# Will this change to a Trainium2 kernel pass its check?

The kernel runs 3 model parts in a row (falcon, hunyuan, whisper) on the 8 cores of one Trainium2 chip. It is written with Tile and Bass and kept as a source tree under src/, which a build step joins into one file. The check builds it, runs it in the instruction-level simulator with the race detector on, and compares the outputs with a reference. The source before the change passes.

## The change

~~~diff
--- a/src/hunyuan/ahead.py
+++ b/src/hunyuan/ahead.py
@@ -91,7 +91,7 @@
         k.stream.section("text", [plan_text(k)])
     last, ops = f.stored[2][1], {}
     for name, size, emit, free in (
-        ("small", 0.6, small, [f.down_pe[3, 2]]), ("text", 1.2, text, []), ("w_o", 4.0, w_o, []),
+        ("small", 0.6, small, [f.down_pe[3, 2]]), ("text", 2.6, text, []), ("w_o", 4.0, w_o, []),
         ("own_rows", 0.3, lambda: load_own_rows(k, k.nc.sync), [settled]),
         ("w_cq", 4.0, w_cq, [*turned, f.down_pe[3, 0]]),
     ):
--- a/src/hunyuan/plan.py
+++ b/src/hunyuan/plan.py
@@ -95,24 +95,22 @@
     turn_mix2(k, 0, 5)
     cross_values(k, 2, pt[2])
     pt.append(cross_turn(k, 3, p[3]))
+    part345 = k.keep("part345", [128, 33])
+    mod_matvec(k, wm345, k.cols, part345[:])
+    k.exchange.broadcast(k.m345[:], part345[:], repeat="R p t -> S p R t")
     accs = [k.bank("coacc", [128, 4, OWN], F32) for _ in range(3)]
     co_part(k, accs, 0, 5)
     cross_values(k, 3, pt[3])
     turn_mix2(k, 5, 8)
-    part345 = k.keep("part345", [128, 33])
-    mod_matvec(k, wm345, k.cols, part345[:])
-    k.exchange.broadcast(k.m345[:], part345[:], repeat="R p t -> S p R t")
     co_part(k, accs, 5, 8)
     turn_mix2(k, 8, KT)
     warm_pe(k, 1, 4)
+    mod_finish(k, k.m345[:, :, 0:2 * KT], k.modT[:, KT:3 * KT], k.vecT[:, KT:3 * KT])
+    prepare_up(k, 0, 3)
     co_part(k, accs, 8, KT)
-    mod_finish(k, k.m345[:, :, 2 * KT:3 * KT], k.modT[:, 3 * KT:4 * KT], k.vecT[:, 3 * KT:4 * KT])
-    split_gate(k)
 def ffn_up(k, load_next):
     nc = k.nc
     centre(k)
-    for g in (0, 4, 8):
-        gate_rows(k, g)
     for k0, k1 in ((0, 3), (3, KT)):
         k.exchange.broadcast(k.cAll[0][:, :, k0:k1, :], k.cT[:, 0, k0:k1, :], repeat="R p m t -> S p R m t")
     deviation(k)
@@ -122,8 +120,11 @@
     k.stream.after_arrival("w_down", k.wdn.loads(), k.rall[:])
     nc.scalar.preload_act_table(ACTF.Gelu_apprx_tanh)
     alloc_ffn(k)
-    mod_finish(k, k.m345[:, :, 0:2 * KT], k.modT[:, KT:3 * KT], k.vecT[:, KT:3 * KT])
-    prepare_up(k, 0, KT)
+    prepare_up(k, 3, KT)
+    mod_finish(k, k.m345[:, :, 2 * KT:3 * KT], k.modT[:, 3 * KT:4 * KT], k.vecT[:, 3 * KT:4 * KT])
+    split_gate(k)
+    for g in (0, 4, 8):
+        gate_rows(k, g)
     own_gate(k)
     load_next()
     up_first(k, {4: lambda: residual_rows(k)})
--- a/src/whisper/loads.py
+++ b/src/whisper/loads.py
@@ -27,6 +27,7 @@
     k.stream.section("whisper", [vectors(k), w_qkv, mem(0) + k.w_ck.loads(), mem(1, 2)])
 def load_rest(k):
     k.stream.section("whisper_rest", k.rest)
+    k.first += [tile[:] for tile in (k.w_oO, *k.mem[1:])]
 def vectors(k):
     rows = [
         ("rowsA", D, ("g_a", "b_a")), ("rowsB", D, ("g_c", "b_c", "g_m", "b_m")),
~~~

## Review

What do the lines of src/hunyuan/plan.py that stand before the moved calls do?

~~~text
$ cat -n src/hunyuan/plan.py | sed -n '1,80p'
1	from src.common.base import ACTF, ALU, BF, F32, block
2	from src.common.evacuate import spread
3	from src.common.exchange import Block
4	from src.common.handover import Rows
5	from src.common.weights import Weight, rows_apart
6	from src.hunyuan.attention import self_attention
7	from src.hunyuan.config import D, E, H, HALF, HID, HT, KT, M_TXT, NT, OWN, SL
8	from src.hunyuan.context import warm_pe
9	from src.hunyuan.cross import (
10	    alloc_cross, co_part, cq_group, cq_norm, cross_scores, cross_turn, cross_values, text_share, turn_mix2,
11	)
12	from src.hunyuan.ffn import alloc_ffn, prepare_up, up_first, up_second
13	from src.hunyuan.mod import mod_finish, mod_matvec, plan_wmod
14	from src.hunyuan.norm2 import centre, deviation, gate_rows, own_gate, residual_rows, split_gate
15	from src.hunyuan.oproj import o_group, residual_base, square, turn_mix
16	from src.hunyuan.qkv import plan_wqkv
17	from src.hunyuan.vectors import plan_early_vectors, turn_vectors
18	def plan_first(k):
19	    k.wm01, plan_m01 = plan_wmod(k, "wmod01", 0, 22 * 128, pieces=2)
20	    vectors = plan_early_vectors(k)
21	    plan = [vectors[0:2], plan_m01[0:1], plan_m01[1:2], plan_m01[2:], vectors[2:], plan_wqkv(k)]
22	    return 3.0, lambda: k.stream.section("hunyuan", plan)
23	def take_rows(k, outbuf, stored):
24	    k.x = [outbuf[t // 2].view(D, 4 * (t % 2), 4) for t in range(NT)]
25	    k.x_stored = stored
26	def to_self_attention(k):
27	    nc = k.nc
28	    k.Kall = k.keep("Kall", [128, 8, 2, M_TXT], BF, "early")
29	    k.Vall = k.keep("Vall", [128, 8, 2, 2, E + 1], BF, "early")
30	    k.mixg = [k.keep(f"mixg{hf}", [HALF, 8, SL], BF, "early") for hf in range(2)]
31	    k.m2, k.m345 = (k.keep(f"mall{n}", [128, 8, n]) for n in (11, 33))
32	    k.exchange.open(Block([k.m2, k.Kall, k.Vall, *k.mixg], 5))
33	    k.cols = [block(j) for j in range(33)]
34	    part2 = k.keep("part2", [128, 11])
35	    def second():
36	        mod_matvec(k, k.wm2, k.cols[0:KT], part2[:])
37	        k.exchange.broadcast(k.m2[:], part2[:], repeat="R p t -> S p R t")
38	        text_share(k)
39	    self_attention(k, second, lambda: turn_vectors(k))
40	def load_w_co(k, store):
41	    k.stream.after_arrival("w_co", [], k.mixg[1][:])
42	    store()
43	    k.wco = square(k, "w_co", rows_apart)
44	    k.stream.section("w_co", [k.wco.loads()])
45	def to_x1(k):
46	    nc = k.nc
47	    nc.scalar.preload_act_table_set("natural_log_exp_and_others")
48	    k.xpT = k.keep("xpT", [128, KT, OWN])
49	    k.x1T = k.keep("x1T", [128, KT, OWN], F32, "early")
50	    k.x1b = k.keep("x1b", [128, KT, OWN], BF, "early")
51	    k.mixT = k.keep("mixT", [128, KT, OWN], BF, "early")
52	    k.u = k.ring("u", [128, 4, OWN], F32, 2, "early")
53	    mod_finish(k, k.m2[:], k.modT[:, 0:KT], k.vecT[:, 0:KT])
54	    residual_base(k)
55	    turn_mix(k, 0)
56	    warm_pe(k, 3, 7)
57	    turn_mix(k, 1)
58	    for g in range(0, KT, 4):
59	        o_group(k, g)
60	def to_x2(k):
61	    nc = k.nc
62	    k.rstd = k.keep("rstd", [128, OWN])
63	    k.qc = k.at("qc", [E, H, OWN], BF)
64	    k.cT = k.at("cT", [128, 2, KT, HALF], BF)
65	    k.x2rows = k.at("x2rows", [OWN, D], BF)
66	    k.rall = k.at("rall", [128, 8, OWN], F32)
67	    k.x2tok = k.at("x2tok", [128, NT, SL], BF)
68	    k.cAll = [k.at("cAll", [128, 8, KT, HALF], BF, plus=8448 * hf) for hf in range(2)]
69	    k.exchange.open(Block([k.m345, *k.cAll, k.rall, k.x2tok], 6))
70	    k.x2T = k.xpT
71	    alloc_cross(k)
72	    q2 = [cq_group(k, 0)]
73	    b0 = k.vcol["b_co"]
74	    nc.vector.tensor_tensor(k.x1T[:], k.x1T[:], spread(k.vecT[:, b0:b0 + KT], OWN), ALU.add)
75	    q2.append(cq_group(k, 1))
76	    cq_norm(k, 0, q2[0])
77	    q2.append(cq_group(k, 2))
78	    cq_norm(k, 1, q2[1])
79	    p, pt = [cross_scores(k, 0)], []
80	    q2.append(cq_group(k, 3))
~~~

The lines showed to_x2 opens a Block of m345, cAll, rall and x2tok on line 69 before the cross part. What do the remaining lines of src/hunyuan/plan.py do around the moved calls, and what follows in ffn_up?

~~~text
$ cat -n src/hunyuan/plan.py | sed -n '80,135p'
80	    q2.append(cq_group(k, 3))
81	    cq_norm(k, 2, q2[2])
82	    p.append(cross_scores(k, 1))
83	    pt.append(cross_turn(k, 0, p[0]))
84	    wm345, plan_m345 = plan_wmod(k, "wmod345", 33 * 128, 33 * 128)
85	    k.wup = Weight(k, "w_up", rows_apart(k.ins["w_up"]), KT, HID, 3)
86	    k.stream.after_arrival("wm345", [*plan_m345, *k.wup.loads()], k.Vall[:])
87	    p.append(cross_scores(k, 2))
88	    cross_values(k, 0, pt[0])
89	    cq_norm(k, 3, q2[3])
90	    pt.append(cross_turn(k, 1, p[1]))
91	    p.append(cross_scores(k, 3))
92	    cross_values(k, 1, pt[1])
93	    pt.append(cross_turn(k, 2, p[2]))
94	    warm_pe(k, 2, 2)
95	    turn_mix2(k, 0, 5)
96	    cross_values(k, 2, pt[2])
97	    pt.append(cross_turn(k, 3, p[3]))
98	    accs = [k.bank("coacc", [128, 4, OWN], F32) for _ in range(3)]
99	    co_part(k, accs, 0, 5)
100	    cross_values(k, 3, pt[3])
101	    turn_mix2(k, 5, 8)
102	    part345 = k.keep("part345", [128, 33])
103	    mod_matvec(k, wm345, k.cols, part345[:])
104	    k.exchange.broadcast(k.m345[:], part345[:], repeat="R p t -> S p R t")
105	    co_part(k, accs, 5, 8)
106	    turn_mix2(k, 8, KT)
107	    warm_pe(k, 1, 4)
108	    co_part(k, accs, 8, KT)
109	    mod_finish(k, k.m345[:, :, 2 * KT:3 * KT], k.modT[:, 3 * KT:4 * KT], k.vecT[:, 3 * KT:4 * KT])
110	    split_gate(k)
111	def ffn_up(k, load_next):
112	    nc = k.nc
113	    centre(k)
114	    for g in (0, 4, 8):
115	        gate_rows(k, g)
116	    for k0, k1 in ((0, 3), (3, KT)):
117	        k.exchange.broadcast(k.cAll[0][:, :, k0:k1, :], k.cT[:, 0, k0:k1, :], repeat="R p m t -> S p R m t")
118	    deviation(k)
119	    k.exchange.broadcast(k.rall[:], k.rstd[:], repeat="R p t -> S p R t")
120	    k.exchange.broadcast(k.cAll[1][:], k.cT[:, 1, :, :], repeat="R p m t -> S p R m t")
121	    k.wdn = Weight(k, "w_down", rows_apart(k.ins["w_down"]), HT, D, 2)
122	    k.stream.after_arrival("w_down", k.wdn.loads(), k.rall[:])
123	    nc.scalar.preload_act_table(ACTF.Gelu_apprx_tanh)
124	    alloc_ffn(k)
125	    mod_finish(k, k.m345[:, :, 0:2 * KT], k.modT[:, KT:3 * KT], k.vecT[:, KT:3 * KT])
126	    prepare_up(k, 0, KT)
127	    own_gate(k)
128	    load_next()
129	    up_first(k, {4: lambda: residual_rows(k)})
130	    for ht in range(HT):
131	        up_second(k, ht)
132	def down_tiles(k):
133	    k.recv = [k.at("recv", [128, 8, SL], BF, plus=2816 * i) for i in range(NT)]
134	    k.outg = [Rows(k.at("outg", [128, 8, SL], BF, plus=2816 * i)) for i in range(NT)]
135	    return [*k.recv, *k.outg]
~~~

The change splits prepare_up into a call (0, 3) before centre and a call (3, KT) after alloc_ffn. What do prepare_up, alloc_ffn and up_first read and allocate in src/hunyuan/ffn.py?

~~~text
$ cat -n src/hunyuan/ffn.py | sed -n '1,80p'
1	from src.common.base import ALU, AXX, BF, ENG, F32, block
2	from src.common.evacuate import ACT, copy, gelu, hi_lo
3	from src.common.ordering import scoped
4	from src.common.tensor import accumulate
5	from src.common.topology import arms
6	from src.hunyuan.config import D, HALF, HT, KT, NT, SL
7	def alloc_ffn(k):
8	    k.hid = k.at("hid", [128, HT, NT, 128], BF)
9	    k.u3 = k.ring("u3", [128, 8, HALF], F32, 3)
10	    k.t4 = k.ring("t4", [128, 4, SL], F32, 2)
11	    k.o = k.ring("o", [128, SL], BF, NT)
12	@scoped
13	def prepare_up(k, k0, k1):
14	    nc = k.nc
15	    if k0 == 0:
16	        s3 = k.s3 = k.keep("s3", [128, KT, 2], BF)
17	        hi_lo(nc, s3[:, :, 0], s3[:, :, 1], k.modT[:, KT:2 * KT])
18	        k.bps = k.bank("bps", [128, HT, 2], F32)
19	        k.bup = k.keep("bup", [128, HT])
20	    for kt in range(k0, k1):
21	        w, s, last = k.wup.row(kt), k.s3[:, kt, :], kt == KT - 1
22	        accumulate(nc, [(k.bps[:, ht, :], w[:, block(ht)], s, ht == 0 and kt == 0, last) for ht in range(HT)])
23	        nc.vector.tensor_scalar(k.wup.row(kt), k.wup.row(kt), k.modT[:, 2 * KT + kt:2 * KT + kt + 1], None, ALU.mult)
24	    if k1 == KT:
25	        nc.vector.tensor_reduce(k.bup[:], k.bps[:], AXX, ALU.add)
26	        nc.vector.tensor_tensor(k.bup[:], k.bup[:], k.vecT[:, k.vcol["b_up"]:k.vcol["b_up"] + HT], ALU.add)
27	def up_matmul(k, up, hf, ht, kts=None):
28	    k.wup.stationary(k.nc, up[:], lambda kt: k.cAll[hf][:, :, kt, :], block(ht), kts)
29	def up_finish(k, up, hf, ht):
30	    nc = k.nc
31	    u = k.u3.next()
32	    nc.vector.tensor_tensor(u[:], up[:], k.rall[:, :, HALF * hf:HALF * hf + HALF], ALU.mult)
33	    dst = k.hid[:, ht, 3 * hf:3 * hf + 3, :].rearrange("p i (r j) -> p r i j", r=8)
34	    gelu(nc, dst, u[:].rearrange("p r (i j) -> p r i j", j=16), k.bup[:, ht:ht + 1])
35	@scoped
36	def up_first(k, meanwhile):
37	    ups = [k.bank("up", [128, 8, HALF], F32) for ht in range(HT)]
38	    for kt in range(KT):
39	        for ht in range(HT):
40	            up_matmul(k, ups[ht], 0, ht, [kt])
41	        if kt in meanwhile:
42	            meanwhile[kt]()
43	    for ht in range(HT):
44	        up_finish(k, ups[ht], 0, ht)
45	@scoped
46	def up_second(k, ht):
47	    up = k.bank("up", [128, 8, HALF], F32)
48	    up_matmul(k, up, 1, ht)
49	    up_finish(k, up, 1, ht)
50	class Down:
51	    def __init__(self, k):
52	        self.k, self.parts = k, {}
53	        self.units = {f"D{tt}{c}": (lambda tt=tt, c=c: self.chunk(tt, c)) for tt in range(NT) for c in range(3)}
54	    def chunk(self, tt, c):
55	        k, nc = self.k, self.k.nc
56	        if c == 0:
57	            at = ("part", 2816 * tt) if tt < 3 else ("recv", 2816 * (tt - 3))
58	            self.parts[tt] = k.at(at[0], [128, D], BF, "part", plus=at[1])
59	        part, cols = self.parts[tt], slice(512 * c, min(512 * c + 512, D))
60	        d = k.bank("dn", [128, 512], F32)[:, 0:cols.stop - cols.start]
61	        k.wdn.moving(nc, d, lambda ht: k.hid[:, ht, tt, :], cols)
62	        def out():
63	            copy(nc, ACT, part[:, cols], d)
64	            if cols.stop == D:
65	                how = dict(rearrange="R p (S n) -> S p R n", sizes={"n": SL})
66	                k.exchange.broadcast(k.recv[tt][:], part[:], "down", **how)
67	        return out
68	    def tile(self, tt):
69	        with self.k.nc.named_scope(f"down_tile{tt}"):
70	            for c in range(3):
71	                self.chunk(tt, c)()
72	    def finish(self, tt):
73	        k, nc = self.k, self.k.nc
74	        with nc.named_scope(f"down_finish{tt}"):
75	            r, o, t4 = k.recv[tt], k.o.next(), k.t4.next()
76	            nc.vector.tensor_tensor(t4[:], r[:, 0:4, :], r[:, 4:8, :], ALU.add)
77	            nc.vector.tensor_tensor(t4[:, 0:2, :], t4[:, 0:2, :], t4[:, 2:4, :], ALU.add)
78	            nc.vector.tensor_tensor(t4[:, 0, :], t4[:, 0, :], t4[:, 1, :], ALU.add)
79	            nc.vector.tensor_tensor(t4[:, 1, :], t4[:, 0, :], k.gsl[:], ALU.mult)
80	            nc.vector.tensor_tensor(o[:], t4[:, 1, :], k.x2tok[:, tt, :], ALU.add)
~~~

The change appends w_oO and the tiles of mem[1:] to k.first in load_rest. What is k.first, k.rest and k.mem in src/whisper/loads.py?

~~~text
$ cat -n src/whisper/loads.py | sed -n '1,51p'
1	from src.common.base import BF, NC
2	from src.common.stream import Load
3	from src.common.vectors import rows_load, side_by_side
4	from src.common.weights import Weight, rows_along
5	from src.whisper.config import CW, D, NF, NK, NM, UP
6	def weight(k, name, cols, per=None, n=NK, **how):
7	    return Weight(k, name, rows_along(k.ins[name][:, :], n), n, cols, per, **how)
8	def load_first(k):
9	    ins, early = k.ins, "early"
10	    k.w_qkv = [weight(k, "w_" + n, CW, frame=early) for n in "qkv"]
11	    k.w_ck = weight(k, "w_ck", 320, 5, frame=early)
12	    k.mem = [k.ahead(f"mem{f}", [128, D], BF) for f in range(NF)]
13	    k.w_cv = weight(k, "w_cv", 320, 5, frame=early)
14	    k.w_oO = k.ahead("w_oO", [128, NC, CW], BF)
15	    k.w_oC = k.ahead("w_oC", [128, 2, CW], BF)
16	    k.w_cq = weight(k, "w_cq", CW, frame=early)
17	    memr = ins["mem"][:, :].rearrange("(f p) d -> p f d", p=128)
18	    wo = ins["w_o"][:, :].rearrange("(i r) c -> r i c", r=320)
19	    mid = ins["w_o"][:, :].rearrange("(i r) c -> i r c", r=320)[:, 128:192].rearrange("i (s q) c -> i s (q c)", q=2)
20	    def mem(*fs):
21	        return [Load(k.mem[f], [(k.mem[f][:], memr[:, f])]) for f in fs]
22	    w_o = [Load(k.w_oO, [(k.w_oO[:, 0::2], wo[0:128]), (k.w_oO[:, 1::2], wo[192:320])])]
23	    w_o += [Load(k.w_oC, [(k.w_oC[:].rearrange("p q c -> p (q c)"), mid)])]
24	    w_qkv = [w.load(0) for w in k.w_qkv]
25	    k.rest = [mem(3, 4), w_o + mem(5), k.w_cq.loads() + k.w_cv.loads()]
26	    k.first += [load.tile[:] for load in [*w_qkv, *k.w_ck.loads(), *k.w_cq.loads(), *k.w_cv.loads()]]
27	    k.stream.section("whisper", [vectors(k), w_qkv, mem(0) + k.w_ck.loads(), mem(1, 2)])
28	def load_rest(k):
29	    k.stream.section("whisper_rest", k.rest)
30	def vectors(k):
31	    rows = [
32	        ("rowsA", D, ("g_a", "b_a")), ("rowsB", D, ("g_c", "b_c", "g_m", "b_m")),
33	        ("rowsO", CW, ("b_o", "b_co", "b_down")), ("b_ck", 320, ("b_ck",)), ("b_cv", 320, ("b_cv",)),
34	        ("b_cq", CW, ("b_cq",)), ("b_up", UP, ("b_up",)),
35	    ]
36	    loads = []
37	    for name, width, inputs in rows:
38	        tile = k.ahead(name, [len(inputs), width], BF)
39	        setattr(k, name, tile)
40	        loads.append(rows_load(k, tile, inputs))
41	    k.b_qkv = k.ahead("b_qkv", [1, 3 * CW], BF)
42	    return loads + [side_by_side(k, k.b_qkv, ("b_q", "b_k", "b_v"), CW)]
43	def late_weights(k):
44	    k.w_coO = k.at("w_coO", [128, NC, CW], BF)
45	    k.w_coC = k.at("w_coC", [64, 4, CW], BF)
46	    wco = k.ins["w_co"][:, :].rearrange("(i r) c -> r i c", r=320)
47	    k.w_up = weight(k, "w_up", UP, 1, whole=True)
48	    k.w_down = weight(k, "w_down", D, 1, NM, whole=True)
49	    co = [Load(k.w_coO, [(k.w_coO[:, 0::2], wco[0:128])]), Load(k.w_coO, [(k.w_coO[:, 1::2], wco[192:320])])]
50	    co += [Load(k.w_coC, [(k.w_coC[:], wco[128:192])])]
51	    return co + k.w_up.loads() + k.w_down.loads(split=2)
~~~

The lines gave these hazards: the bank of bps held across centre and deviation; wm345 and w_up read earlier on the tensor engine; k.first. Where does src/ name k.at, k.ahead, first and bank?

~~~text
$ grep -rnE 'def (at|bank|keep|ring|ahead|scoped)\b|\.first\b|k\.early|\.place|def warm_pe' src
src/hunyuan/context.py:13:def warm_pe(k, n, b):
src/whisper/mlp.py:107:    for ap in k.first:
src/whisper/plan.py:41:    k.first += [t[:] for t in shared if t is not k.OUT]
src/whisper/loads.py:26:    k.first += [load.tile[:] for load in [*w_qkv, *k.w_ck.loads(), *k.w_cq.loads(), *k.w_cv.loads()]]
src/whisper/context.py:12:        self.first = []
src/whisper/context.py:13:    def ahead(self, name, shape, dtype):
src/whisper/context.py:15:        self.first.append(tile[:])
src/schedule.py:14:    def ahead(*args):
src/common/arena.py:15:    def bank(self, name, shape, dtype, bank):
src/common/arena.py:46:        self.arena, self.places, self.banks = arena, places, banks
src/common/arena.py:50:    def at(self, key, shape, dtype, name=None, plus=0):
src/common/arena.py:51:        return self.arena.tile(name or key, shape, dtype, self.places[key] + plus)
src/common/arena.py:52:    def keep(self, name, shape, dtype, frame=None):
src/common/arena.py:56:    def ring(self, key, shape, dtype, n=1, frame=None):
src/common/arena.py:59:        if key in self.places:
src/common/arena.py:60:            return Ring(self.arena, key, shape, dtype, self.places[key], n)
src/common/arena.py:62:    def bank(self, key, shape, dtype, at=None, name=None):
src/common/weights.py:13:            if key in k.memory.places:
src/common/context.py:30:    def keep(self, name, shape, dtype=F32, frame=None):
src/common/context.py:32:    def ring(self, key, shape, dtype, n=1, frame=None):
src/common/ordering.py:14:def scoped(stage):
~~~

The lines showed that cT, hid and w_up are made with k.at or Weight, and bps with k.bank. How does src/common/arena.py place them?

~~~text
$ cat -n src/common/arena.py | sed -n '1,67p'
1	from src.common.base import bytes_of
2	from src.common.layout import END
3	BANK = 2048
4	class Arena:
5	    def __init__(self, tc, stack):
6	        self.sbuf = stack.enter_context(tc.sbuf_pool(name="arena", bufs=1))
7	        self.psum = stack.enter_context(tc.psum_pool(name="banks", bufs=1))
8	        self.serial = 0
9	    def _name(self, name):
10	        self.serial += 1
11	        return f"{name}_{self.serial}"
12	    def tile(self, name, shape, dtype, offset):
13	        assert offset + bytes_of(shape, dtype) <= END, (name, shape, offset)
14	        return self.sbuf.tile(list(shape), dtype, name=self._name(name), offset=offset)
15	    def bank(self, name, shape, dtype, bank):
16	        return self.psum.tile(list(shape), dtype, name=self._name(name), offset=BANK * bank)
17	class Frame:
18	    def __init__(self, arena, spans):
19	        self.arena, self.spans = arena, [list(span) for span in spans]
20	    def take(self, size):
21	        for span in self.spans:
22	            if span[0] + size <= span[1]:
23	                span[0] += size
24	                return span[0] - size
25	        raise MemoryError(f"{size} bytes, left: {self.spans}")
26	    def tile(self, name, shape, dtype):
27	        return self.arena.tile(name, shape, dtype, self.take(bytes_of(shape, dtype)))
28	class Ring:
29	    def __init__(self, arena, name, shape, dtype, offset=0, n=1, banks=None):
30	        self.arena, self.name, self.shape, self.dtype = arena, name, shape, dtype
31	        self.offset, self.banks, self.turn = offset, banks, 0
32	        self.n = n if banks is None else len(banks)
33	    def next(self):
34	        k, self.turn = self.turn % self.n, self.turn + 1
35	        if self.banks is not None:
36	            return self.arena.bank(self.name, self.shape, self.dtype, self.banks[k])
37	        return self.arena.tile(self.name, self.shape, self.dtype, self.offset + k * bytes_of(self.shape, self.dtype))
38	class Turns:
39	    def __init__(self, tiles):
40	        self.tiles, self.turn = tiles, 0
41	    def next(self):
42	        self.turn += 1
43	        return self.tiles[(self.turn - 1) % len(self.tiles)]
44	class Memory:
45	    def __init__(self, arena, places, kept, banks, **frames):
46	        self.arena, self.places, self.banks = arena, places, banks
47	        self.kept = Frame(arena, kept)
48	        self.frames = {name: Frame(arena, spans) for name, spans in frames.items()}
49	        self.taken = dict.fromkeys(banks, 0)
50	    def at(self, key, shape, dtype, name=None, plus=0):
51	        return self.arena.tile(name or key, shape, dtype, self.places[key] + plus)
52	    def keep(self, name, shape, dtype, frame=None):
53	        return self.frame(frame).tile(name, shape, dtype)
54	    def frame(self, name):
55	        return self.kept if name is None else self.frames[name]
56	    def ring(self, key, shape, dtype, n=1, frame=None):
57	        if key in self.banks:
58	            return Ring(self.arena, key, shape, dtype, banks=self.banks[key])
59	        if key in self.places:
60	            return Ring(self.arena, key, shape, dtype, self.places[key], n)
61	        return Ring(self.arena, key, shape, dtype, self.frame(frame).take(n * bytes_of(shape, dtype)), n)
62	    def bank(self, key, shape, dtype, at=None, name=None):
63	        if at is None:
64	            banks = self.banks[key]
65	            at = banks[self.taken[key] % len(banks)]
66	            self.taken[key] += 1
67	        return self.arena.bank(name or key, shape, dtype, at)
~~~

The lines showed that placement is asked for by name and offset. Which base offsets and banks does src/common/layout.py give?

~~~text
$ cat -n src/common/layout.py | sed -n '1,80p'
1	KB = 1024
2	END = 207 * KB + 512
3	SHARED = (209920, END)
4	FALCON = dict(
5	    w_up0=0, w_up1=16 * KB,
6	    x_late=0,
7	    h_in=16 * KB,
8	    w_o=32 * KB,
9	    mix_in=48 * KB,
10	    outbuf=32 * KB,
11	    own=76 * KB,
12	    h2=64 * KB,
13	    x2=80 * KB,
14	    mix_src=88 * KB,
15	    x=92 * KB, xn=100 * KB, h=108 * KB, w_qkv=124 * KB, v=148 * KB, ka=153 * KB, qa=161 * KB, pt=169 * KB,
16	    mix=181 * KB, junk=182 * KB,
17	    w_up2=92 * KB, w_up3=108 * KB, w_down1=124 * KB, w_down2=140 * KB, recv=156 * KB, part=168 * KB,
18	    rest=181 * KB,
19	)
20	FALCON_KEPT = [(189 * KB, SHARED[0])]
21	FALCON_BANKS = dict(acc=(0, 1), s0=(2,), s1=(3,), st=(4,), pv=(6, 7))
22	R4 = 0
23	R0 = R4 + 24640
24	R5 = R0 + 32768
25	E1 = R5 + 13824
26	R2 = E1 + 21440
27	R1 = R2 + 34144
28	R3 = R1 + 30976
29	E2 = R3 + 16896
30	E3 = E2 + 23904
31	HUNYUAN = dict(
32	    wmod01=R2, bm01r=R2 + 11264, wqkv=R2 + 16896, bqkvr=R2 + 28512, cond=R2 + 29568, hrows=R2 + 29920,
33	    bqkv=R2 - 1056, sq=R2 - 1568, ss=R2 - 1184, hT=R2, zn=R2 + 30048, wmod2=R3, z=R3 + 5632,
34	    w_o=R1, w_cq=R0, w_co=R2, qT=R4, kT=R4 + 3072, V=R4 + 6144, pt=R4 + 8288, mix=R4 + 22112,
35	    memx=R0 + 8128, wckv=R5 + 8192,
36	    wmod345=R0, p=R4, cpt=R4 + 4096, mix2=R4 + 7168, mix2T=R4 + 9984, q2=R4 + 12096, x2b=R4 + 13632, csq=R4 + 15744,
37	    qc=R5, cT=R5 + 3072, x2rows=R5 + 5184, rall=R5 + 8000, x2tok=R5 + 11072, cAll=R3,
38	    w_up=R1, part=R1 + 16896, w_down=R0, gate=R0 + 16896, hid=R0 + 22528,
39	    t4=R4, o=R4 + 5632, xb=R4 + 7168, u3=R4 + 17856, recv=R2, outg=R2 + 16896,
40	)
41	EARLY = [(E1, R2 - 1568), (E2, E3)]
42	HUNYUAN_KEPT = [(E3, SHARED[0])]
43	HUNYUAN_BANKS = dict(
44	    condT=(5,), modps=(6, 7, 3), b01ps=(5,), bqkvps=(6,), turnh=(4,), turnv=(0,),
45	    tp=(4, 5, 6, 7),
46	    se=(0, 1, 2, 0, 1, 5), s=(0, 1), st=(2, 4), row=(7,), pv=(6,),
47	    xot=(1, 2), mxt=(3,), acc=(0, 1, 2),
48	    cacc=(0, 1), cs=(3, 4, 7, 3, 0, 1, 4, 7), css=(2,), ctp=(5,), cpv=(6,), m2t=(2,), coacc=(0, 1, 7),
49	    mean=(3,), var=(4,), gps=(5, 6, 5), bps=(7,), xps=(6, 7),
50	    up=(0, 1, 2, 3, 4, 5), dn=(0, 1, 2, 3, 4, 0, 1, 2, 3, 4, 0, 1, 2, 3, 4, 0, 1, 0),
51	)
52	WHISPER = dict(memT=R1, w_up=R0, w_down=R2, w_coO=R0 + 22528, w_coC=R0 + 25088)
53	WHISPER_EARLY = [(E1, R2), (E2, E3), (R4 + 9280, R4 + 17856)]
54	WHISPER_BESIDE = [(R3, E2), (R1 + 15360, R1 + 16896), (R5, R5 + 11072), (R4 + 17856, R0), (R0 + 31744, R5),
55	                  (R1 + 25344, R3), (R0 + 16896, R0 + 22528)]
56	WHISPER_BEHIND = [(R1 + 16896, R1 + 25344), (R0 + 26368, R0 + 31744), (R0 + 12800, R0 + 16896), (R4, R4 + 9280),
57	                  (R2 + 12800, R2 + 16896), (R2 + 19712, R1)]
58	WHISPER_KEPT = WHISPER_BESIDE + WHISPER_BEHIND
59	WHISPER_BANKS = dict(
60	    lnA=(5,), hT=(7, 5), b_qkv=(2,), xres=(3,), qk=(6,), v=(7,),
61	    qkT=(5,), qkcT=(7,), s=(6, 5, 7), sPT=(6,), smix=(5,),
62	    memT=(0, 1), kv=(2, 3, 4), kv_late=(6, 7),
63	    x=(5, 6), gram=(7,),
64	    cqrows=(0,), cqgb=(5,), cq=(7,), cqT=(7,), cqcT=(5,),
65	    cs=(0, 3), PT=(0, 3, 1, 4), norm=(0,), co=(2,), coc=(5,),
66	    upgb=(4,), x2t=(7,), up=(0, 1, 2, 3, 4), dn=(7, 5, 0), ln3=(6,), red=(4,),
67	)
68	def _apart(what, spans):
69	    spans = sorted(spans)
70	    for (_, end), (start, _) in zip(spans, spans[1:]):
71	        assert end <= start, (what, end, start)
72	def _of(places, **sizes):
73	    return [(places[key], places[key] + size) for key, size in sizes.items()]
74	def check():
75	    for kept in (FALCON_KEPT, HUNYUAN_KEPT + EARLY, WHISPER_KEPT + WHISPER_EARLY):
76	        _apart("spans of a layer", kept + [SHARED])
77	    down = _of(FALCON, w_up0=32 * KB, outbuf=32 * KB, h2=12 * KB, own=3 * KB, x2=8 * KB, w_down1=32 * KB,
78	               recv=24 * KB, rest=8 * KB)
79	    first = _of(HUNYUAN, wmod01=11264, bm01r=5632, wqkv=11616, bqkvr=1056, cond=352, hrows=192, bqkv=1056, sq=384, ss=128)
80	    _apart("hunyuan's first weights beside falcon's down phase", down + FALCON_KEPT + first)
~~~

The layout lists coacc=(0, 1, 7) on line 48 and bps=(7,) on line 49, and the change opens bps before co_part(k, accs, 8, KT). Does co_part in src/hunyuan/cross.py write and read all three accumulators up to its last call?

~~~text
$ cat -n src/hunyuan/cross.py | sed -n '80,139p'
80	    for i in range(4):
81	        nc.tensor.matmul(ss[:, i:i + 1], q2[:, i, :], k.ones[0:E, 0:1], start=True, stop=True)
82	    rsqrt_act(nc, k.rq[:, hs], ss[:], 1.0 / E, k.eps)
83	@scoped
84	def cross_scores(k, g):
85	    nc = k.nc
86	    neg = k.cneg.next()
87	    sc = []
88	    for i in range(0, 4, 2):
89	        s = k.csps.next()
90	        for j in range(2):
91	            h = 4 * g + i + j
92	            nc.tensor.matmul(s[:, j, :], k.qc[0:E, h, :], k.Kall[0:E, h // 2, h % 2, :], start=True, stop=True)
93	        row_max(nc, neg[:, i:i + 2], s[:], negate=True)
94	        sc.append(s)
95	    nc.vector.tensor_tensor(neg[:], neg[:], k.rq[:, 4 * g:4 * g + 4], ALU.mult)
96	    p = k.p.next()
97	    for i in range(4):
98	        h = 4 * g + i
99	        exp_rows(nc, p[:, i, :], sc[i // 2][:, i % 2, :], neg[:, i:i + 1], k.rq[:, h:h + 1])
100	    return p
101	@scoped
102	def cross_turn(k, g, p):
103	    nc = k.nc
104	    tp = k.bank("ctp", [128, 8, OWN], BF)
105	    turn(nc, [(tp[:, 2 * i + j, :], p[:, i, block(j)]) for i in range(4) for j in range(2)], k.ident)
106	    pt = k.cpt.next()
107	    copy(nc, DVE, pt[:], tp[:])
108	    return pt
109	@scoped
110	def cross_values(k, g, pt):
111	    nc = k.nc
112	    pv = k.bank("cpv", [OWN, 4, E + 1], F32)
113	    for i in range(4):
114	        h = 4 * g + i
115	        chain(nc, pv[:, i, :], [(pt[:, 2 * i + j, :], k.Vall[:, h // 2, j, h % 2, :]) for j in range(2)])
116	    divide_by_sums(nc, k.mix2[:, 4 * g:4 * g + 4, :], pv, k.crec.next()[:])
117	@scoped
118	def turn_mix2(k, m0, m1):
119	    nc = k.nc
120	    m2 = k.mix2[:].rearrange("p h e -> p (h e)")
121	    tp = k.bank("m2t", [128, 8, OWN], BF)
122	    turn(nc, [(tp[:, m - m0, :], m2[:, block(m)]) for m in range(m0, m1)], k.ident)
123	    copy(nc, DVE, k.mix2T[:, m0:m1, :], tp[:, 0:m1 - m0, :])
124	@scoped
125	def co_part(k, accs, k0, k1):
126	    for g in range(0, KT, 4):
127	        n = min(4, KT - g)
128	        slots = []
129	        for mm in range(n):
130	            for kt in range(k0, k1):
131	                w, opens = k.wco.row(kt)[:, block(g + mm)], mm == 0 and kt == 0
132	                slots.append((accs[g // 4][:, mm, :], w, k.mix2T[:, kt, :], opens, kt == KT - 1))
133	        accumulate(k.nc, slots)
134	        if k1 == KT:
135	            co_finish(k, accs[g // 4], g, n)
136	def co_finish(k, acc, g, n):
137	    nc = k.nc
138	    nc.vector.tensor_tensor(k.x2T[:, g:g + n, :], acc[:, 0:n, :], k.x1T[:, g:g + n, :], ALU.add)
139	    copy(nc, ACT, k.x2b[:, g:g + n, :], k.x2T[:, g:g + n, :])
~~~

The arena lines place a bank as a pool tile at an explicit offset of 2048 times the bank. The question of tiles that overlap by explicit offset is open. Which lines of docs mention overlap, release or deadlock for such tiles?

~~~text
$ grep -rnE 'overlap|releas|deadlock' docs
(library or docs, not printed)
~~~

The lines showed co_part writes accs[2], in bank 7, for its last kt range and co_finish reads it after, while bps is opened in bank 7 before that. The docs search pointed to docs/trainium-docs/programming-models/02-tile.md line 48 on tiles placed by offset. What happens to an older tile used after a newer one on the same bytes is written?

~~~text
$ cat -n docs/trainium-docs/programming-models/02-tile.md | sed -n '30,92p'
(library or docs, not printed)
~~~

The docs page says of tiles placed with offset= that a tile's first write waits for the last use of tiles written earlier on its bytes. Accumulators of bank 7 are used after bps is opened. Does src/ keep the traced order per engine, or let Tile reorder?

~~~text
$ grep -rnE 'manual_schedule|TileContext|tile_context|priority|keep_order|in_order' src
src/hunyuan/attention.py:4:from src.common.planner import in_order
src/hunyuan/attention.py:75:    in_order("E00 R1 M200 E01 M210 M201 E02 M211 M202 E10 M212 V00 R2 M300 E11 V01 M310 M301 E12 M311 V02", jobs)
src/hunyuan/attention.py:76:    in_order("M302 E20 M312 V10 R3 E21 V11 E22 V12 X0 E30 V20 E31 V21 E32 L V22 V30 V31 V32 X1", jobs)
src/common/context.py:16:        stack.enter_context(tc.manual_schedule())
src/common/planner.py:114:def in_order(words, jobs):
~~~

src/common/context.py line 16 enters a manual schedule. Where do the docs say in which order the scheduler emits instructions of one engine, under manual schedule or otherwise?

~~~text
$ grep -rnE 'manual_schedule|program order|trace order|Deadlock detected' docs/trainium-docs/programming-models/02-tile.md
(library or docs, not printed)
~~~

The docs lines gave the rule: inside a manual_schedule region each listed engine, or every engine where engines= is absent, issues in written order, and the compile stops with a deadlock where the slot of a pool that an instruction waits for is freed by nothing but an instruction written later on that same engine. src/common/context.py line 16 showed manual_schedule entered with no engine list, and ahead already puts w_oO and mem in first, so that edit repeats holds. Bank 7 decides: co_part writes accs[2] on the tensor engine after the first bps matmul that must wait for it. The gate move past alloc_ffn and the size 2.6 stay open.

## Verdict

1. The change puts prepare_up(k, 0, 3) before co_part(k, accs, 8, KT); prepare_up opened bps only after it before (plan.py 108, 126).
2. Layout.py 48 and 49: coacc=(0, 1, 7), bps=(7,). Plan.py 98 takes three coacc banks in turn, so accs[2] lies in bank 7, and so does bps (arena.py 15-16, 62-67).
3. In co_part (cross.py 125-135) group g = 8 writes accs[2] with matmuls in each call, and co_finish (line 138) reads it after the last one.
4. The Tile page says of tiles placed with offset= that a tile's first write waits for the last use of tiles written earlier on its bytes. The first bps matmul (ffn.py 22) thus waits for the co_finish read of accs[2], which needs the co_part(8, KT) matmuls.
5. Those matmuls now stand behind bps on the tensor engine. Context.py 16 enters manual_schedule() without engines, so every engine issues in written order and those matmuls cannot move ahead of bps. The wait for the slot thus depends on tensor-engine work written after the instruction that needs the slot, and the build cannot order this.
6. Other risks: w_oO and mem are made with k.ahead (loads.py 12, 14) and so are already in first (whisper/context.py 13-15), so k.first gains repeated holds. The gate placement, the early w_up and wm345 reads and the size 2.6 remain open, weighed below the certain cycle.

Forecast: deadlock.

## The check

~~~text
tile_stack_falcon_hunyuan_whisper.py: 51 modules, 3524 lines
E   concourse.bass_interp.DeadlockException: Deadlock detected!
E   Tile bps_626_12747 (needed by I-12749, InstMatmult from src/common/tensor.py:7) is waiting for a slot of tag 'offset=14336 bytes=2048 bufs=1 align_bytes=32' of pool 'banks' (bufs=1); all of that tag's slots are held by coacc_619_12623.
E   If the tiles on a line above must be live at the same time, raise bufs= for their tag or give some of them another tag.
E   If tiles on the same bytes must be live at the same time, give one of them other bytes, for example with offset= or a larger ring window.
Core 0 deadlocked waiting for tile slot bps_626_12747 (space=PSUM, bytes=262144, tag=Some("offset=14336 bytes=2048 bufs=1 align_bytes=32_banks_98")) in I-12749
(cores stuck: [0]; every core's waits and its program are in check.log)
1 failed
~~~

## Finding the cause

The build stopped because bps needs the slot at offset 14336, which is bank 7, held by coacc, as the layout lines had it. A free bank is needed from prepare_up(k, 0, 3) to its last read. Which lines name the bps bank or bank numbers for warm?

~~~text
$ grep -rnE '\bwarm\(|warm_pe\(|keep_warm\(|k\.bps|at=[0-9]|\.bank\(.*at=' src
src/hunyuan/plan.py:56:    warm_pe(k, 3, 7)
src/hunyuan/plan.py:94:    warm_pe(k, 2, 2)
src/hunyuan/plan.py:107:    warm_pe(k, 1, 4)
src/hunyuan/ffn.py:18:        k.bps = k.bank("bps", [128, HT, 2], F32)
src/hunyuan/ffn.py:22:        accumulate(nc, [(k.bps[:, ht, :], w[:, block(ht)], s, ht == 0 and kt == 0, last) for ht in range(HT)])
src/hunyuan/ffn.py:25:        nc.vector.tensor_reduce(k.bup[:], k.bps[:], AXX, ALU.add)
src/hunyuan/context.py:13:def warm_pe(k, n, b):
src/hunyuan/context.py:14:    k.warm(n, b, k.ones)
src/whisper/plan.py:50:    run, warm = k.bg.run, lambda n, bank=4: keep_warm(k, n, bank)
src/whisper/plan.py:104:    bg, run, warm = k.bg, k.bg.run, lambda n, bank: keep_warm(k, n, bank)
src/whisper/plan.py:148:    warm(1, 6)
src/whisper/plan.py:152:    warm(1, 6)
src/whisper/plan.py:157:    keep_warm(k, 6, 6)
src/whisper/plan.py:159:    co_projection(k, lambda: keep_warm(k, 2, 3))
src/whisper/plan.py:163:    keep_warm(k, 4, 6)
src/whisper/plan.py:167:    keep_warm(k, 6, 5)
src/whisper/context.py:17:def keep_warm(k, n, bank):
src/whisper/context.py:18:    k.warm(n, bank, k.zeros)
src/common/tensor.py:14:def warm(nc, n, outs, operand):
src/common/context.py:34:    def warm(self, n, bank, operand):
src/common/context.py:35:        warm(self.nc, n, [self.bank("warm", [P, 512], F32, at=bank)[:]], operand)
src/falcon/constants.py:18:        warm(nc, count, [junk[:, n % 2, n // 2, :] for n in range(8)], k.ident)
src/falcon/ln1.py:95:            after = k.keep_warm("warm_v", 16, [k.last_pe], 20.4)
src/falcon/ln1.py:108:    k.keep_warm("warm_k", 8, [k.turned], 19.9)
src/falcon/ln1.py:113:    project(0, at, after=k.keep_warm("warm_q", 16, [turned], 0.6))
~~~

The output named the tile bps and the pool banks. Whether whisper work that uses banks is written within this span is open. Where does src/ call to_x2, ffn_up, load_rest and the background of whisper?

~~~text
$ grep -rnE 'to_x2|ffn_up|load_rest|load_first|background|Down\(|down_tiles' src
src/hunyuan/plan.py:60:def to_x2(k):
src/hunyuan/plan.py:111:def ffn_up(k, load_next):
src/hunyuan/plan.py:133:def down_tiles(k):
src/whisper/plan.py:3:from src.whisper.background import background, swap_k, swap_v
src/whisper/plan.py:10:from src.whisper.loads import late_weights, load_rest
src/whisper/plan.py:48:    k.bg = background(k)
src/whisper/plan.py:57:    load_rest(k)
src/whisper/loads.py:8:def load_first(k):
src/whisper/loads.py:28:def load_rest(k):
src/whisper/background.py:7:def background(k):
src/schedule.py:10:from src.whisper.loads import load_first as load_whisper
src/schedule.py:21:    hunyuan.to_x2(h)
src/schedule.py:22:    hunyuan.ffn_up(h, load_next=lambda: load_whisper(w))
src/schedule.py:23:    tiles = [*hunyuan.down_tiles(h), *whisper.receive_tiles(w)]
src/schedule.py:27:    down = Down(h)
~~~

The order of the tail of to_x2 and of ffn_up as changed decides which bank is free. What do these lines now hold in src/hunyuan/plan.py?

~~~text
$ cat -n src/hunyuan/plan.py | sed -n '84,136p'
84	    wm345, plan_m345 = plan_wmod(k, "wmod345", 33 * 128, 33 * 128)
85	    k.wup = Weight(k, "w_up", rows_apart(k.ins["w_up"]), KT, HID, 3)
86	    k.stream.after_arrival("wm345", [*plan_m345, *k.wup.loads()], k.Vall[:])
87	    p.append(cross_scores(k, 2))
88	    cross_values(k, 0, pt[0])
89	    cq_norm(k, 3, q2[3])
90	    pt.append(cross_turn(k, 1, p[1]))
91	    p.append(cross_scores(k, 3))
92	    cross_values(k, 1, pt[1])
93	    pt.append(cross_turn(k, 2, p[2]))
94	    warm_pe(k, 2, 2)
95	    turn_mix2(k, 0, 5)
96	    cross_values(k, 2, pt[2])
97	    pt.append(cross_turn(k, 3, p[3]))
98	    part345 = k.keep("part345", [128, 33])
99	    mod_matvec(k, wm345, k.cols, part345[:])
100	    k.exchange.broadcast(k.m345[:], part345[:], repeat="R p t -> S p R t")
101	    accs = [k.bank("coacc", [128, 4, OWN], F32) for _ in range(3)]
102	    co_part(k, accs, 0, 5)
103	    cross_values(k, 3, pt[3])
104	    turn_mix2(k, 5, 8)
105	    co_part(k, accs, 5, 8)
106	    turn_mix2(k, 8, KT)
107	    warm_pe(k, 1, 4)
108	    mod_finish(k, k.m345[:, :, 0:2 * KT], k.modT[:, KT:3 * KT], k.vecT[:, KT:3 * KT])
109	    prepare_up(k, 0, 3)
110	    co_part(k, accs, 8, KT)
111	def ffn_up(k, load_next):
112	    nc = k.nc
113	    centre(k)
114	    for k0, k1 in ((0, 3), (3, KT)):
115	        k.exchange.broadcast(k.cAll[0][:, :, k0:k1, :], k.cT[:, 0, k0:k1, :], repeat="R p m t -> S p R m t")
116	    deviation(k)
117	    k.exchange.broadcast(k.rall[:], k.rstd[:], repeat="R p t -> S p R t")
118	    k.exchange.broadcast(k.cAll[1][:], k.cT[:, 1, :, :], repeat="R p m t -> S p R m t")
119	    k.wdn = Weight(k, "w_down", rows_apart(k.ins["w_down"]), HT, D, 2)
120	    k.stream.after_arrival("w_down", k.wdn.loads(), k.rall[:])
121	    nc.scalar.preload_act_table(ACTF.Gelu_apprx_tanh)
122	    alloc_ffn(k)
123	    prepare_up(k, 3, KT)
124	    mod_finish(k, k.m345[:, :, 2 * KT:3 * KT], k.modT[:, 3 * KT:4 * KT], k.vecT[:, 3 * KT:4 * KT])
125	    split_gate(k)
126	    for g in (0, 4, 8):
127	        gate_rows(k, g)
128	    own_gate(k)
129	    load_next()
130	    up_first(k, {4: lambda: residual_rows(k)})
131	    for ht in range(HT):
132	        up_second(k, ht)
133	def down_tiles(k):
134	    k.recv = [k.at("recv", [128, 8, SL], BF, plus=2816 * i) for i in range(NT)]
135	    k.outg = [Rows(k.at("outg", [128, 8, SL], BF, plus=2816 * i)) for i in range(NT)]
136	    return [*k.recv, *k.outg]
~~~

The lines showed prepare_up(k, 0, 3) on line 109 and co_part(k, accs, 8, KT) on line 110. Bank 6 serves cpv until line 103 and gps from line 127, after line 123 has reduced bps; warm_pe on line 107 names bank 4. Does the build order the kernel once bps lies in bank 6?

The build names tile bps waiting for the slot at offset 14336, which is 7 times 2048, so bank 7, held by coacc. Layout lines 48 and 49 give coacc=(0, 1, 7) and bps=(7,), so the third accumulator and bps share bank 7. The change put prepare_up(k, 0, 3) on line 109 of src/hunyuan/plan.py, before co_part(k, accs, 8, KT) on line 110. The first bps matmul has to wait for the co_finish read of accs[2] (src/hunyuan/cross.py line 138), and that read needs matmuls which stand behind bps on the tensor engine under manual_schedule. Before the change bps was opened after co_part had ended. Bank 6 is free there: cross_values on line 103 is its last user in cross.py, and gate_rows on line 127 takes it after the reduce of bps.

~~~diff
--- a/src/common/layout.py
+++ b/src/common/layout.py
@@ -46,7 +46,7 @@
     se=(0, 1, 2, 0, 1, 5), s=(0, 1), st=(2, 4), row=(7,), pv=(6,),
     xot=(1, 2), mxt=(3,), acc=(0, 1, 2),
     cacc=(0, 1), cs=(3, 4, 7, 3, 0, 1, 4, 7), css=(2,), ctp=(5,), cpv=(6,), m2t=(2,), coacc=(0, 1, 7),
-    mean=(3,), var=(4,), gps=(5, 6, 5), bps=(7,), xps=(6, 7),
+    mean=(3,), var=(4,), gps=(5, 6, 5), bps=(6,), xps=(6, 7),
     up=(0, 1, 2, 3, 4, 5), dn=(0, 1, 2, 3, 4, 0, 1, 2, 3, 4, 0, 1, 2, 3, 4, 0, 1, 0),
 )
 WHISPER = dict(memT=R1, w_up=R0, w_down=R2, w_coO=R0 + 22528, w_coC=R0 + 25088)
~~~

The scheduler should no longer find the wait between bps and coacc, since bank 6 is free from line 103 to line 127 of src/hunyuan/plan.py. The kernel likely builds, runs and matches the reference; the size 2.6 and the earlier w_up reads are the remaining doubts.

~~~text
tile_stack_falcon_hunyuan_whisper.py: 51 modules, 3524 lines
Relative error of output 0 in the simulator: 4.741e-03
Relative error of output 1 in the simulator: 5.486e-03
Relative error of output 2 in the simulator: 7.070e-03
1 passed
~~~

## Why

In src/common/layout.py, coacc=(0, 1, 7) and bps=(7,) put the third accumulator of src/hunyuan/plan.py and the tile bps in bank 7. The change moved the first prepare_up call, which opens bps, ahead of co_part(k, accs, 8, KT), whose matmuls write that accumulator before co_finish reads it on the vector engine. Under the manual_schedule() of src/common/context.py, those matmuls stood behind the first bps matmul on the tensor engine. Tile's scheduler stopped the build: bps waited for the slot at offset 14336, held by coacc. With bps=(6,) as the one further edit, the check passed. In these runs, a tile first written ahead of the last matmuls into an older accumulator on its bank failed; written after them, or in a bank whose older tile had had its last use, it held.

Read before the verdict: src/hunyuan/plan.py:1-80, src/hunyuan/plan.py:80-135, src/hunyuan/ffn.py:1-80, src/whisper/loads.py:1-51, src/common/arena.py:1-67, src/common/layout.py:1-80, src/hunyuan/cross.py:80-139, docs/trainium-docs/programming-models/02-tile.md:30-92.
